# Will this change to a Trainium2 kernel pass its check?

The kernel runs 3 model parts in a row (stable3, qwenmoe, mobilellm) on the 8 cores of one Trainium2 chip. It is written with Tile and Bass and kept as a source tree under src/, which a build step joins into one file. The check builds it, runs it in the instruction-level simulator with the race detector on, and compares the outputs with a reference. The source before the change passes.

## The change

~~~diff
--- a/src/mobilellm/attend.py
+++ b/src/mobilellm/attend.py
@@ -88,6 +88,7 @@
     a = dve.inc(nc.vector.tensor_copy(out=pt[:], in_=ps[:96, 0:256].rearrange("p (s r) -> p s r", s=2)[:, :, 0:108]))
     pe.wait(nc.scalar, spread)
     b = act.inc(nc.scalar.copy(out=mem["pn"][:], in_=mem.bank[PN][:SEQ, 0:108]))
+    nc.scalar.preload_act_table(ACT.Silu)
     return a, b
 def mix(kit, shown):
     nc, mem, stream = kit.nc, kit.mem, kit.stream
--- a/src/mobilellm/out.py
+++ b/src/mobilellm/out.py
@@ -2,7 +2,7 @@
 from src.common.lines import section
 from src.mobilellm.config import ROWS_MINE, SEQ, TILES
 OUT, SUM = 3, 4
-def run(kit):
+def run(kit, upto):
     nc, mem, stream = kit.nc, kit.mem, kit.stream
     pe, dve, freed = (kit.lines[n] for n in ("pe", "dve", "freed"))
     x2, pay, sq = mem["x2"], mem["pay"], mem["sq4"]
@@ -13,6 +13,8 @@
             for k in range(TILES):
                 mm = nc.tensor.matmul(mem.bank[OUT][:rows, 64 * i:64 * i + 48], lhsT=w[:, k, first:first + rows], rhs=mix[:, k],
                                       start=k == 0, stop=k == TILES - 1)
+                if i == k == 0:
+                    stream.issue(upto, hold=(pe, pe.inc(mm)))
         stream.free(mm, "mo_o")
         freed.wait(nc.vector, stream.count_of("mo_o"))
         for i, (first, rows) in enumerate(ROWS_MINE):
--- a/src/qwenmoe/layer.py
+++ b/src/qwenmoe/layer.py
@@ -25,23 +25,18 @@
                 sec.ends(line, count, mem.bank[b])
         for t in (mem["gain2"], mem["tab16"], mem.bank[7]):
             sec.ends(lines["act"], lines["act"].total, t)
-def rest_begin(kit):
+def rest(kit, experts):
     mem, freed = kit.mem, kit.lines["freed"]
-    with section(kit, "qw_rest_begin") as sec:
-        down.seed(kit, DOWN_B, B)
-        down.matmuls(kit, "b", DOWN_B, B, experts=(0, 1))
-        for name in ("hid2", "place", "y0"):
-            sec.ends(freed, freed.total, mem[name])
-        for b in DOWN_B:
-            sec.ends(freed, freed.total, mem.bank[b])
-def rest_end(kit):
-    mem = kit.mem
-    with section(kit, "qw_rest_end") as sec:
-        done = down.matmuls(kit, "b", DOWN_B, B, experts=(2, 3))
-        counts = down.store(kit, "b", DOWN_B, B, done, mem["part2"], 1152)
+    with section(kit, f"qw_rest{experts[0]}") as sec:
+        if 0 in experts:
+            down.seed(kit, DOWN_B, B)
+        done = down.matmuls(kit, "b", DOWN_B, B, experts=experts)
+        tensors = [mem["hid2"], *(mem.bank[b] for b in DOWN_B)] + [mem["place"], mem["y0"]] * (0 in experts)
+        counts = {freed: freed.total}
+        if 3 in experts:
+            counts = down.store(kit, "b", DOWN_B, B, done, mem["part2"], 1152)
+            tensors.append(mem["part2"])
         for line, count in counts.items():
-            for name in ("hid2", "part2"):
-                sec.ends(line, count, mem[name])
-            for b in DOWN_B:
-                sec.ends(line, count, mem.bank[b])
+            for t in tensors:
+                sec.ends(line, count, t)
 
--- a/src/schedule.py
+++ b/src/schedule.py
@@ -17,8 +17,8 @@
 def loads(ins):
     b = qwenmoe_config.loads_down(ins, "b", qwenmoe_config.B)
     return (stable3_config.loads(ins) + qwenmoe_config.loads_in(ins) + qwenmoe_config.loads_down(ins, "a", qwenmoe_config.A)
-            + stable3_rest.loads(ins) + mobilellm_config.loads_project(ins) + mobilellm_config.loads_past(ins, "k") + b[:2]
-            + mobilellm_config.loads_past(ins, "v") + b[2:] + mobilellm_config.loads_out(ins) + mobilellm_config.loads_mlp(ins))
+            + stable3_rest.loads(ins) + mobilellm_config.loads_project(ins) + mobilellm_config.loads_past(ins, "k") + b[:1]
+            + mobilellm_config.loads_past(ins, "v") + b[1:3] + mobilellm_config.loads_out(ins) + b[3:] + mobilellm_config.loads_mlp(ins))
 def run(tc, ins, outs):
     kit = Kit(tc, ins, outs)
     mem = kit.mem = Arena(kit.nc)
@@ -36,23 +36,24 @@
     vectors.spread(kit)
     head.run(kit)
     x.at("h2").slots_to_all(mem["ht2"], mem["h2t"])
-    qwenmoe.run(kit, "qw_down_b1")
+    qwenmoe.run(kit, "qw_down_b0")
     x.at("y1 parts").features_to_owners(mem["gotf"], mem["part2"], MINE, hold=True)
     stable3_rest.run(kit)
     x.at("row parts").rows_to_owners((mem["got2"], mem["part2"], 0, 1152), (mem["got_o"], mem["part_o"], 0, 512))
 def third_layer(kit, mem, x):
     nc, outs = kit.nc, kit.outs
-    project.run(kit, "mo_down")
+    project.run(kit, "mo_up")
     x.at("qkv parts").sequences_to_owners(mem["gq"], mem["pq"])
     keys.run(kit)
-    qwenmoe.rest_begin(kit)
+    qwenmoe.rest(kit, (0,))
     attend.run(kit)
     x.at("mix").slots_to_all(mem["mt_all"], mem["mt"])
-    qwenmoe.rest_end(kit)
+    qwenmoe.rest(kit, (1, 2))
     outputs.rows(kit, "y1a", "got2", 0, 3, 384, 5)
     outputs.rows(kit, "y0r", "got_o", 0, 1, 512, 6)
-    out.run(kit)
+    out.run(kit, "mo_down")
     x.at("h4").mine_to_all(mem["h4a"], mem["h4b"], mem["pay"], mem["ss_row"], mem["ss_all"])
+    qwenmoe.rest(kit, (3,))
     mlp.run(kit)
     x.at("rest parts").rows_to_owners((mem["got2"], mem["part2"], 1152, 2048))
     x.at("rows").to_rank0(row_pieces(mem["out0"], mem["y0"], 4, 512) + row_pieces(mem["out0"], mem["y0r"], 1, 512, 2048)
~~~

## Review

The change splits the last qwenmoe down pass into three pieces, reorders weight loads, moves the issue of loads and preloads Silu. Which files make up src/, so that the sections and stream can be opened?

~~~text
$ wc -l src/*
    1 src/NAME
  206 src/build.py
   57 src/common/arena.py
   33 src/common/consts.py
   66 src/common/exchange.py
   12 src/common/kit.py
   30 src/common/lines.py
   13 src/common/outputs.py
   26 src/common/shards.py
   69 src/common/stream.py
   59 src/common/vectors.py
    3 src/common/warm.py
    6 src/main.py
  130 src/mobilellm/attend.py
   38 src/mobilellm/config.py
   17 src/mobilellm/finish.py
   35 src/mobilellm/keys.py
   65 src/mobilellm/mlp.py
   35 src/mobilellm/out.py
   60 src/mobilellm/project.py
   35 src/qwenmoe/config.py
   48 src/qwenmoe/down.py
   48 src/qwenmoe/experts.py
   50 src/qwenmoe/head.py
   46 src/qwenmoe/layer.py
   68 src/schedule.py
   23 src/stable3/config.py
   31 src/stable3/down.py
   44 src/stable3/gate_up.py
   35 src/stable3/layer.py
   59 src/stable3/norm.py
   26 src/stable3/rest.py
 1474 total
~~~

The list shows src/common/stream.py, lines.py and src/qwenmoe/down.py among the files of src/. How does stream.py place weight loads, order them, and hold or free their slots?

~~~text
$ cat -n src/common/stream.py | sed -n '1,69p'
1	from dataclasses import dataclass, field
2	from src.common.arena import RING, size_of
3	from src.common.kit import BF16
4	from src.common.lines import Line
5	SEMS = 16
6	@dataclass
7	class Load:
8	    name: str
9	    shape: list
10	    pieces: object
11	    tensor: object = None
12	    ready: int = 0
13	    line: object = None
14	    after: int = -1
15	    dmas: list = field(default_factory=list)
16	class Stream:
17	    def __init__(self, kit, loads):
18	        self.kit, self.loads, self.issued, self.released = kit, loads, 0, 0
19	        self.by_name = {ld.name: ld for ld in loads}
20	        self.lines = [Line(kit.tc, f"load{i}") for i in range(SEMS)]
21	        for line in self.lines:
22	            kit.lines[line.name] = line
23	        self.freed = kit.lines["freed"] = Line(kit.tc, "freed")
24	        self.plan()
25	    def plan(self):
26	        at, spans, counts = 0, [], [0] * SEMS
27	        for i, ld in enumerate(self.loads):
28	            n = size_of(ld.shape, BF16)
29	            if at + n > RING:
30	                at = 0
31	            ld.tensor = self.kit.mem.put(f"w{i}", ld.shape, BF16, self.kit.mem.ring_at + at)
32	            ld.after = max([i - SEMS] + [k for k, (a, b) in enumerate(spans) if a < at + n and at < b])
33	            spans.append((at, at + n))
34	            at += n
35	            ld.line, ld.dmas = self.lines[i % SEMS], ld.pieces(ld.tensor)
36	            counts[i % SEMS] += 16 * len(ld.dmas)
37	            ld.ready = counts[i % SEMS]
38	        for i in range(1, len(self.loads)):
39	            self.loads[i].after = max(self.loads[i].after, self.loads[i - 1].after)
40	    def issue(self, upto, hold=None):
41	        sync = self.kit.nc.sync
42	        if hold:
43	            hold[0].wait(sync, hold[1])
44	        last = self.loads.index(self.by_name[upto])
45	        while self.issued <= last:
46	            ld = self.loads[self.issued]
47	            if ld.after >= 0:
48	                self.freed.wait(sync, ld.after + 1)
49	            for dst, src in ld.dmas:
50	                count = ld.line.inc(sync.dma_start(out=dst, in_=src), 16)
51	            assert count == ld.ready
52	            self.issued += 1
53	    def wait(self, engine, name):
54	        ld = self.by_name[name]
55	        ld.line.wait(engine, ld.ready)
56	        return ld.tensor
57	    def free(self, inst, name):
58	        assert self.loads[self.released].name == name, (name, self.loads[self.released].name)
59	        self.released += 1
60	        self.freed.inc(inst)
61	    def count_of(self, name):
62	        return self.loads.index(self.by_name[name]) + 1
63	    def begin(self):
64	        self.first = self.released, self.issued
65	    def ends(self, sec):
66	        for i in range(self.first[0], self.released):
67	            sec.ends(self.freed, i + 1, self.loads[i].tensor)
68	        for ld in self.loads[max(self.released, self.first[1]):self.issued]:
69	            sec.ends(ld.line, ld.ready, ld.tensor)
~~~

stream.py showed the load ring and its release order. What do lines.py and its section helper wait for at the begin and end of a section?

~~~text
$ cat -n src/common/lines.py | sed -n '1,30p'
1	from contextlib import contextmanager
2	class Line:
3	    def __init__(self, tc, name):
4	        self.sem = tc.alloc_semaphore(name)
5	        self.name = name
6	        self.total = 0
7	        self.entry = 0
8	    def inc(self, inst, n=1):
9	        inst.then_inc(self.sem, n)
10	        self.total += n
11	        return self.total
12	    def wait(self, engine, count):
13	        engine.wait_ge(self.sem, max(0, count - self.entry))
14	class Section:
15	    def __init__(self):
16	        self.done = {}
17	    def ends(self, line, count, *tensors):
18	        self.done.setdefault((line.sem, count - line.entry), []).extend(t[:] for t in tensors)
19	@contextmanager
20	def section(kit, name):
21	    for line in kit.lines.values():
22	        line.entry = line.total
23	    kit.stream.begin()
24	    sec = Section()
25	    with kit.tc.tile_critical(name=name, done=sec.done):
26	        yield sec
27	        kit.stream.ends(sec)
28	        for line in kit.lines.values():
29	            if line.total > line.entry:
30	                sec.done.setdefault((line.sem, line.total - line.entry), [])
~~~

lines.py line 13 makes each wait relative to the section's entry, and lines 28 to 30 put into done the end of each line that was incremented in the section. In which order does schedule.py call the sections?

~~~text
$ cat -n src/schedule.py | sed -n '1,68p'
1	from concourse.engine_type import EngineType
2	from src.common import consts, outputs, vectors
3	from src.common.arena import Arena
4	from src.common.exchange import Exchange, mine_pieces, row_pieces
5	from src.common.kit import Kit
6	from src.common.lines import Line
7	from src.common.stream import Stream
8	from src.mobilellm import attend, finish, keys, mlp, out, project
9	from src.mobilellm import config as mobilellm_config
10	from src.mobilellm.config import MINE
11	from src.qwenmoe import config as qwenmoe_config
12	from src.qwenmoe import head
13	from src.qwenmoe import layer as qwenmoe
14	from src.stable3 import config as stable3_config
15	from src.stable3 import layer as stable3
16	from src.stable3 import rest as stable3_rest
17	def loads(ins):
18	    b = qwenmoe_config.loads_down(ins, "b", qwenmoe_config.B)
19	    return (stable3_config.loads(ins) + qwenmoe_config.loads_in(ins) + qwenmoe_config.loads_down(ins, "a", qwenmoe_config.A)
20	            + stable3_rest.loads(ins) + mobilellm_config.loads_project(ins) + mobilellm_config.loads_past(ins, "k") + b[:2]
21	            + mobilellm_config.loads_past(ins, "v") + b[2:] + mobilellm_config.loads_out(ins) + mobilellm_config.loads_mlp(ins))
22	def run(tc, ins, outs):
23	    kit = Kit(tc, ins, outs)
24	    mem = kit.mem = Arena(kit.nc)
25	    kit.lines = {name: Line(tc, name) for name in ("xin", "tab", "vin", "small", "place", "pe", "act", "dve", "pool")}
26	    with mem.stack, tc.manual_schedule(engines={EngineType.Pool, EngineType.SP}), Exchange(kit) as x:
27	        kit.stream = Stream(kit, loads(ins))
28	        consts.embed(kit)
29	        first_layer(kit, mem, x)
30	        second_layer(kit, mem, x)
31	        third_layer(kit, mem, x)
32	def first_layer(kit, mem, x):
33	    stable3.run(kit, "qw_up31")
34	    x.at("y0 parts").rows_to_owners((mem["got1"], mem["part1"], 0, 2048))
35	def second_layer(kit, mem, x):
36	    vectors.spread(kit)
37	    head.run(kit)
38	    x.at("h2").slots_to_all(mem["ht2"], mem["h2t"])
39	    qwenmoe.run(kit, "qw_down_b1")
40	    x.at("y1 parts").features_to_owners(mem["gotf"], mem["part2"], MINE, hold=True)
41	    stable3_rest.run(kit)
42	    x.at("row parts").rows_to_owners((mem["got2"], mem["part2"], 0, 1152), (mem["got_o"], mem["part_o"], 0, 512))
43	def third_layer(kit, mem, x):
44	    nc, outs = kit.nc, kit.outs
45	    project.run(kit, "mo_down")
46	    x.at("qkv parts").sequences_to_owners(mem["gq"], mem["pq"])
47	    keys.run(kit)
48	    qwenmoe.rest_begin(kit)
49	    attend.run(kit)
50	    x.at("mix").slots_to_all(mem["mt_all"], mem["mt"])
51	    qwenmoe.rest_end(kit)
52	    outputs.rows(kit, "y1a", "got2", 0, 3, 384, 5)
53	    outputs.rows(kit, "y0r", "got_o", 0, 1, 512, 6)
54	    out.run(kit)
55	    x.at("h4").mine_to_all(mem["h4a"], mem["h4b"], mem["pay"], mem["ss_row"], mem["ss_all"])
56	    mlp.run(kit)
57	    x.at("rest parts").rows_to_owners((mem["got2"], mem["part2"], 1152, 2048))
58	    x.at("rows").to_rank0(row_pieces(mem["out0"], mem["y0"], 4, 512) + row_pieces(mem["out0"], mem["y0r"], 1, 512, 2048)
59	                          + row_pieces(mem["out1"], mem["y1a"], 3, 384))
60	    x.at("mlp parts").features_to_owners(mem["got4"], mem["part4"], MINE)
61	    nc.sync.dma_start(out=outs[0][:, :], in_=mem["out0"][:])
62	    nc.sync.dma_start(out=outs[1][:, 0:1152], in_=mem["out1"][:])
63	    outputs.rows(kit, "y1b", "got2", 1152, 2, 448, 6)
64	    x.at("rest rows").to_rank0(row_pieces(mem["out1b"], mem["y1b"], 2, 448))
65	    finish.run(kit)
66	    x.at("y2 rows").to_rank0(mine_pieces(mem["out2"], mem["y2"], MINE))
67	    nc.sync.dma_start(out=outs[1][:, 1152:], in_=mem["out1b"][:])
68	    nc.sync.dma_start(out=outs[2][:, :], in_=mem["out2"][:])
~~~

The layer calls the down module, whose lines were not yet read. How do seed, matmuls and store in src/qwenmoe/down.py use the banks, the start and stop flags and the semaphores when the experts are split?

~~~text
$ cat -n src/qwenmoe/down.py | sed -n '1,48p'
1	from src.qwenmoe.config import EXPERTS, HID
2	def pieces(cols):
3	    out = []
4	    for i, (first, width) in enumerate(cols):
5	        a = first
6	        while a < first + width:
7	            end = min(first + width, (a // 512 + 1) * 512)
8	            out.append((i, a - first, a // 512, a % 512, end - a))
9	            a = end
10	    return out
11	def seed(kit, banks, cols):
12	    nc, mem = kit.nc, kit.mem
13	    seen = set()
14	    for i, at, n, src, width in pieces(cols):
15	        nc.tensor.matmul(mem.bank[banks[i]][:96, at:at + width], lhsT=mem["place"][:, n, :], rhs=mem["y0"][:, src:src + width],
16	                         start=i not in seen, stop=False, skip_group_check=True)
17	        seen.add(i)
18	def matmuls(kit, part, banks, cols, hid_ready=None, experts=range(EXPERTS)):
19	    nc, mem, pe, stream = kit.nc, kit.mem, kit.lines["pe"], kit.stream
20	    base, done = cols[0][0], []
21	    for e in experts:
22	        load = f"qw_down_{part}{e}"
23	        w = stream.wait(nc.tensor, load)
24	        if hid_ready:
25	            kit.lines["dve"].wait(nc.tensor, hid_ready[e])
26	        last = e == EXPERTS - 1
27	        order = [(m, i) for i in range(len(cols)) for m in range(3)] if last else [(m, i) for m in range(3) for i in range(len(cols))]
28	        for m, i in order:
29	            first, width = cols[i]
30	            mm = nc.tensor.matmul(mem.bank[banks[i]][:96, 0:width], lhsT=mem["hid2"][:HID[m], 3 * e + m, :],
31	                                  rhs=w[:HID[m], m, first - base:first - base + width], start=False, stop=last and m == 2, skip_group_check=True)
32	            if last and m == 2 and i < len(cols) - 1:
33	                done.append(pe.inc(mm))
34	        stream.free(mm, load)
35	    return done
36	def store(kit, part, banks, cols, done, dst, at):
37	    nc, mem = kit.nc, kit.mem
38	    base = cols[0][0]
39	    counts = {}
40	    for i, (first, width) in enumerate(cols):
41	        eng, line, op = ((nc.vector, kit.lines["dve"], nc.vector.tensor_copy), (nc.scalar, kit.lines["act"], nc.scalar.copy))[i % 2]
42	        if i < len(cols) - 1:
43	            kit.lines["pe"].wait(eng, done[i])
44	        else:
45	            kit.lines["freed"].wait(eng, kit.stream.count_of(f"qw_down_{part}3"))
46	        a = at + first - base
47	        counts[line] = line.inc(op(out=dst[:, a:a + width], in_=mem.bank[banks[i]][:96, 0:width]))
48	    return counts
~~~

The down module takes EXPERTS and HID from the qwenmoe configuration. What are A, B, the load names and the load shapes in src/qwenmoe/config.py?

~~~text
$ cat -n src/qwenmoe/config.py | sed -n '1,35p'
1	from src.common.stream import Load
2	D, F = 2048, 352
3	EXPERTS = 4
4	J = 2
5	TILES = 16
6	CHUNKS = TILES // J
7	HID = [128, 128, 96]
8	GATE, UP = (0, 2), (1, 3)
9	HALVES = 2
10	STEP = CHUNKS // HALVES
11	A = [(0, 384), (384, 384), (768, 384)]
12	B = [(1152, 448), (1600, 448)]
13	DOWN_A, DOWN_B = (4, 5, 6), (5, 6)
14	def matrix(ins, name, e):
15	    return ins[f"qwenmoe_w_{name}"][e] if e < 3 else ins[f"qwenmoe_w_s{name[0]}"]
16	def loads_in(ins):
17	    out = []
18	    for e in range(EXPERTS):
19	        for name in ("gate", "up"):
20	            w = matrix(ins, name, e).rearrange("(c p j) n -> p c (j n)", p=128, j=J)
21	            for h in range(HALVES):
22	                src = w[:, STEP * h:STEP * h + STEP]
23	                out.append(Load(f"qw_{name}{e}{h}", [128, STEP, J * F], lambda t, src=src: [(t[:], src)]))
24	    return out
25	def loads_down(ins, part, cols):
26	    first, end = cols[0][0], cols[-1][0] + cols[-1][1]
27	    cuts = {"a": ((0, end - first),), "b": ((0, 512), (512, end - first))}[part]
28	    out = []
29	    for e in range(EXPERTS):
30	        w = matrix(ins, "down", e)[:, first:end]
31	        main, tail = w[0:256].rearrange("(k p) n -> p k n", p=128), w[256:352]
32	        def pieces(t, main=main, tail=tail):
33	            return [(dst[..., a:b], src[..., a:b]) for a, b in cuts for dst, src in ((t[:, 0:2, :], main), (t[:96, 2, :], tail))]
34	        out.append(Load(f"qw_down_{part}{e}", [128, 3, end - first], pieces))
35	    return out
~~~

The change also moves the issue of loads into src/mobilellm/out.py. Which waits, increments and banks surround the changed loop there?

~~~text
$ cat -n src/mobilellm/out.py | sed -n '1,35p'
1	from src.common.kit import ALU
2	from src.common.lines import section
3	from src.mobilellm.config import ROWS_MINE, SEQ, TILES
4	OUT, SUM = 3, 4
5	def run(kit):
6	    nc, mem, stream = kit.nc, kit.mem, kit.stream
7	    pe, dve, freed = (kit.lines[n] for n in ("pe", "dve", "freed"))
8	    x2, pay, sq = mem["x2"], mem["pay"], mem["sq4"]
9	    mix = mem["mt_all"][:].rearrange("p r (k b) -> p k r b", b=SEQ)
10	    with section(kit, "mo_out") as sec:
11	        w = stream.wait(nc.tensor, "mo_o")
12	        for i, (first, rows) in enumerate(ROWS_MINE):
13	            for k in range(TILES):
14	                mm = nc.tensor.matmul(mem.bank[OUT][:rows, 64 * i:64 * i + 48], lhsT=w[:, k, first:first + rows], rhs=mix[:, k],
15	                                      start=k == 0, stop=k == TILES - 1)
16	        stream.free(mm, "mo_o")
17	        freed.wait(nc.vector, stream.count_of("mo_o"))
18	        for i, (first, rows) in enumerate(ROWS_MINE):
19	            op = nc.vector.tensor_tensor(out=x2[:rows, i, :], in0=mem.bank[OUT][:rows, 64 * i:64 * i + 48], in1=mem["xt"][:rows, i, :], op=ALU.add)
20	        dve.wait(nc.vector, dve.inc(op))
21	        for i, (first, rows) in enumerate(ROWS_MINE):
22	            op = nc.vector.tensor_tensor(out=sq[:rows, i, :], in0=x2[:rows, i, :], in1=x2[:rows, i, :], op=ALU.mult)
23	        squared = dve.inc(op)
24	        for i, (first, rows) in enumerate(ROWS_MINE):
25	            op = nc.vector.tensor_scalar(out=pay[:rows, i, :], in0=x2[:rows, i, :], scalar1=mem["gm"][:rows, i:i + 1], scalar2=None, op0=ALU.mult)
26	        dve.inc(op)
27	        dve.wait(nc.tensor, squared)
28	        for i, (first, rows) in enumerate(ROWS_MINE):
29	            mm = nc.tensor.matmul(mem.bank[SUM][0:1, 0:48], lhsT=kit.c32["ones"][:rows, 0:1], rhs=sq[:rows, i, :], start=i == 0, stop=i == 1)
30	        pe.wait(nc.vector, pe.inc(mm))
31	        done = dve.inc(nc.vector.tensor_copy(out=mem["ss_row"][:], in_=mem.bank[SUM][0:1, 0:48]))
32	        for name in ("mt_all", "xt", "x2", "pay", "sq4", "gm", "ss_row", "tab32"):
33	            sec.ends(dve, done, mem[name])
34	        for b in (OUT, SUM):
35	            sec.ends(dve, done, mem.bank[b])
~~~

Hazards: banks 5 and 6 of DOWN_B stay open until expert 3 while schedule.py lines 52 and 53 pass 5 and 6, and the pe count in out.py. What does the last argument of outputs.rows select in src/common/outputs.py?

~~~text
$ cat -n src/common/outputs.py | sed -n '1,13p'
1	from src.common.lines import section
2	def rows(kit, name, got, first, blocks, width, bank):
3	    nc, mem, pe, dve = kit.nc, kit.mem, kit.lines["pe"], kit.lines["dve"]
4	    with section(kit, f"rows_{name}") as sec:
5	        ps = mem.bank[bank]
6	        for n in range(blocks):
7	            at = first + width * n
8	            mm = nc.tensor.matmul(ps[32 * n:32 * n + 32, 0:width], lhsT=kit.c16["fold12"][:96, :], rhs=mem[got][:, at:at + width],
9	                                  start=True, stop=True, tile_position=(0, 32 * n))
10	        pe.wait(nc.vector, pe.inc(mm))
11	        done = dve.inc(nc.vector.tensor_copy(out=mem[name][:], in_=ps[:32 * blocks, 0:width]))
12	        for t in (mem[name], mem[got], mem["tab16"], ps):
13	            sec.ends(dve, done, t)
~~~

outputs.py lines 5 to 9 show that the argument is a bank: rows writes bank 5 and 6 with start=True between expert 2 and expert 3. How do the docs describe start, accumulation and skip_group_check on a PSUM bank that another matmul has restarted in between?

~~~text
$ grep -rnE 'skip_group_check|start=True|start flag|accumulat' docs
(library or docs, not printed)
~~~

The docs search pointed to memories/02-psum.md, lines 105 to 131. What do those lines say a start=True clears, and what does a later start=False then do?

~~~text
$ cat -n docs/trainium-docs/memories/02-psum.md | sed -n '100,140p'
(library or docs, not printed)
~~~

02-psum.md lines 109 to 129: start=True clears the bits of the whole bank in the written quadrants, and a later start=False overwrites where clear and adds where set. Do the docs name a simulator error when a start=True matmul, without skip_group_check, meets a bank whose earlier group was never stopped?

~~~text
$ grep -rnE 'skip_group_check|close the group|pending.*(group|zero)|group.*pending|open group|group check' docs/trainium-docs
(library or docs, not printed)
~~~

down.py lines 16 and 31 skip the group check and outputs.py line 8 does not; 02-psum.md lines 156 to 169 describe the check. Do skipped matmuls open a group for it, so that rows would raise?

~~~text
$ cat -n docs/trainium-docs/memories/02-psum.md | sed -n '154,176p'
(library or docs, not printed)
~~~

02-psum.md lines 166 to 173: a skipped matmul opens no group, so rows likely raises no error, and, with the check skipped, a restart that clears the bits of a group still being summed gives wrong numbers without an error. Open points: the part of tile_critical that orders sections and the preload's lowering were not read. Does the changed kernel give wrong values?

## Verdict

1. The change splits part b into experts (0), (1, 2) and (3); expert 3 and the store move behind outputs.rows and mo_out.
2. Before, rest_end stored banks 5 and 6 to part2 before schedule.py lines 52 and 53.
3. Now those lines run between experts 2 and 3 with banks 5 and 6, which are DOWN_B (config.py line 13). outputs.py lines 8 and 9 write columns 0:384 of bank 5 and 0:512 of bank 6 with start=True, over part of the seed and the sums of experts 0 to 2. down.py line 31 then adds expert 3 with start=False onto y1a and y0r; in columns 384:448 of the first three quadrants of bank 5 the bits are clear, so expert 3 overwrites. The store puts this in part2 from 1152. Declaring the banks in done likely orders the sections, but does not preserve the sums.
4. No group error: the down matmuls skip the check and open no group.
5. The out.py hold waits for pe's first increment in that section; the second comes later on the tensor engine.
6. Silu preload: its lowering was not read, open.
7. Item 3 weighs most: wrong values.

Forecast: wrong values.

## The check

~~~text
tile_stack_stable3_qwenmoe_mobilellm.py: 30 modules, 1298 lines
Relative error of output 0 in the simulator: 3.066e-03
Relative error of output 1 in the simulator: 9.771e-01
Relative error of output 2 in the simulator: 6.289e-03
E   AssertionError: relative error 9.770622e-01 > 2e-2 in output 1
E   assert 0.9770621897636605 < 0.02
1 failed
~~~

## Finding the cause

The output answers yes: output 1 has relative error 9.77e-01, while outputs 0 and 2 pass. Rows need banks other than 5 and 6 at schedule.py lines 52 and 53; banks 0 and 1 end in attend and reopen in mlp. Which lines of src/schedule.py call outputs.rows and qwenmoe.rest, and with which banks?

~~~text
$ grep -rnE 'outputs\.rows|warm\(|^OUT|^GATE|mem\.bank\[|qwenmoe\.rest' src/schedule.py
48:    qwenmoe.rest(kit, (0,))
51:    qwenmoe.rest(kit, (1, 2))
52:    outputs.rows(kit, "y1a", "got2", 0, 3, 384, 5)
53:    outputs.rows(kit, "y0r", "got_o", 0, 1, 512, 6)
56:    qwenmoe.rest(kit, (3,))
64:    outputs.rows(kit, "y1b", "got2", 1152, 2, 448, 6)
~~~

schedule.py gives the bank assignments around the rows. Which bank does warm in src/common/warm.py write, and with which flags?

~~~text
$ cat -n src/common/warm.py | sed -n '1,3p'
1	def warm(kit, bank, count):
2	    for _ in range(count):
3	        kit.nc.tensor.matmul(kit.mem.bank[bank][:], lhsT=kit.c16["ident"], rhs=kit.mem["gain2"][:], start=True, stop=True)
~~~

The y1b rows at bank 6 run after expert 3; which banks does src/mobilellm/finish.py take, so that a moved bank for y1a and y0r stays free of it?

~~~text
$ cat -n src/mobilellm/finish.py | sed -n '1,17p'
1	from src.common.lines import section
2	from src.mobilellm.config import ROWS_MINE
3	SUM = 0
4	def run(kit):
5	    nc, mem, pe, dve = kit.nc, kit.mem, kit.lines["pe"], kit.lines["dve"]
6	    with section(kit, "mo_finish") as sec:
7	        for i, (first, rows) in enumerate(ROWS_MINE):
8	            nc.tensor.matmul(mem.bank[SUM][:48, first:first + rows], lhsT=mem["x2"][:rows, i, :], rhs=kit.c32["ident"][:rows, 0:rows],
9	                             start=i == 0, stop=False, skip_group_check=True)
10	        for r in range(8):
11	            mm = nc.tensor.matmul(mem.bank[SUM][:48, 0:144], lhsT=kit.c16["ident"][:48, 0:48], rhs=mem["got4"][:, r, :], start=False, stop=r == 7,
12	                                  skip_group_check=True)
13	        pe.wait(nc.vector, pe.inc(mm))
14	        done = dve.inc(nc.vector.tensor_copy(out=mem["y2"][:], in_=mem.bank[SUM][:48, 0:144]))
15	        for name in ("got4", "x2", "y2", "tab16", "tab32"):
16	            sec.ends(dve, done, mem[name])
17	        sec.ends(dve, done, mem.bank[SUM])
~~~

schedule.py lines 52 and 53 pass banks 5 and 6 ahead of expert 3 on line 56; warm.py and finish.py show no accumulation open there in banks 0 and 1: finish takes bank 0 later, and attend closes both earlier. Does output 1 come within 2e-2 when y1a takes bank 0 and y0r bank 1?

The message names output 1, relative error 9.770622e-01 against 2e-2. The change's lines qwenmoe.rest(kit, (1, 2)) at schedule.py line 51 and qwenmoe.rest(kit, (3,)) at line 56 leave the sums of part b open in DOWN_B, banks 5 and 6. Lines 52 and 53 then write y1a into bank 5 and y0r into bank 6 with start=True (outputs.py lines 8 and 9), which destroys the y0 seed and the sums of experts 0 to 2 there. Expert 3 adds with start=False (down.py line 31) and store copies the damaged sums to part2 from column 1152, which the rest parts exchange sends and y1b folds into output 1. The skipped group check raises nothing.

~~~diff
--- a/src/schedule.py
+++ b/src/schedule.py
@@ -49,8 +49,8 @@
     attend.run(kit)
     x.at("mix").slots_to_all(mem["mt_all"], mem["mt"])
     qwenmoe.rest(kit, (1, 2))
-    outputs.rows(kit, "y1a", "got2", 0, 3, 384, 5)
-    outputs.rows(kit, "y0r", "got_o", 0, 1, 512, 6)
+    outputs.rows(kit, "y1a", "got2", 0, 3, 384, 0)
+    outputs.rows(kit, "y0r", "got_o", 0, 1, 512, 1)
     out.run(kit, "mo_down")
     x.at("h4").mine_to_all(mem["h4a"], mem["h4b"], mem["pay"], mem["ss_row"], mem["ss_all"])
     qwenmoe.rest(kit, (3,))
~~~

The check likely passes: banks 5 and 6 then keep the seed and the sums of experts 0 to 2 until expert 3 and the store, so output 1 falls below 2e-2, likely near 5e-3, and outputs 0 and 2 stay where they are.

~~~text
tile_stack_stable3_qwenmoe_mobilellm.py: 30 modules, 1298 lines
Relative error of output 0 in the simulator: 3.066e-03
Relative error of output 1 in the simulator: 4.716e-03
Relative error of output 2 in the simulator: 6.289e-03
1 passed
~~~

## Why

The change leaves the sums of part b open in banks 5 and 6 (DOWN_B) after `qwenmoe.rest(kit, (1, 2))` in src/schedule.py, while expert 3 and the store to part2 come later. In between, `outputs.rows` wrote y1a into bank 5 and y0r into bank 6 with `start=True`, over part of the seed and the sums of experts 0 to 2; expert 3 then ran with `start=False`. Output 1 failed with relative error 9.771e-01. With y1a in bank 0 and y0r in bank 1, and nothing else altered, it fell to 4.716e-03 and the check passed. Both banks moved in one patch, so the runs do not separate their shares. In these versions, y1a and y0r in banks 5 and 6 held after part b's store and failed before it, whereas banks 0 and 1 held before it.

Read before the verdict: src/common/stream.py:1-69, src/common/lines.py:1-30, src/schedule.py:1-68, src/qwenmoe/down.py:1-48, src/qwenmoe/config.py:1-35, src/mobilellm/out.py:1-35, src/common/outputs.py:1-13, docs/trainium-docs/memories/02-psum.md:100-140, docs/trainium-docs/memories/02-psum.md:154-176.
